# Will this change to a Trainium2 kernel pass its check?

The kernel runs 3 model parts in a row (whispe, codegen350, persimmon) on the 8 cores of one Trainium2 chip. It is written with Tile and Bass and kept as a source tree under src/, which a build step joins into one file. The check builds it, runs it in the instruction-level simulator with the race detector on, and compares the outputs with a reference. The source before the change passes.

## The change

~~~diff
--- a/src/common/attention.py
+++ b/src/common/attention.py
@@ -38,7 +38,7 @@
             for i in range(2):
                 out = rows[:, h, i * PARTS : (i + 1) * PARTS]
                 k.nc.tensor.matmul(out, lhsT=self.nmax[c][:, h, i : i + 1], rhs=k.consts.ident[:], start=True, stop=True)
-        k.nc.vector.tensor_copy(out=self.q[HEAD : HEAD + 1, :, at], in_=rows)
+        k.nc.scalar.copy(out=self.q[HEAD : HEAD + 1, :, at], in_=rows)
     def weights(self, c, h, pair):
         k, nc = self.k, self.k.nc
         ps = k.banks.f32(f"{self.tag}_st", self._next("st"))
--- a/src/schedule.py
+++ b/src/schedule.py
@@ -42,9 +42,9 @@
     for one in (w_qkv.load, w_out.load, w_hand.load, c_norm.load, c_hand.load, p_finish.load):
         one(k, group)
     k.nc.scalar.preload_act_table_set(EXP_SET)
-    k.stream.run(w_plan.LOADS)
+    k.stream.run(w_plan.LOADS[:3])
     k.stream.small(k.nc.sync, group)
-    k.stream.run(c_plan.LOADS)
+    k.stream.run(w_plan.LOADS[3:] + c_plan.LOADS)
     for one in (w_up.load, c_up.load, p_up.load):
         one(k)
     w_attend.prepare(k)
--- a/src/whispe/attend.py
+++ b/src/whispe/attend.py
@@ -17,7 +17,7 @@
     view = side.rearrange("p (s j t) -> p j s t", s=8, t=16)
     j = 2 * c if lead else 0
     return view[:, j : j + 2]
-def send(k, rows, n):
+def send(k, rows):
     src = k["w.mix"][:, 8 * rows.start : 8 * rows.stop]
     k.exchange.scatter(mixed(k, rows.start, rows.stop), src, "R p (S c) -> S p R c")
 def emitter(k, c):
@@ -27,33 +27,28 @@
             out=own, in0=mixed_rows.rearrange(split, s=8, t=16), in1=rec.rearrange(split, s=8, t=16), op=ALU.mult
         )
     return emit
-def scores(a, c):
-    for i in (2 * c, 2 * c + 1):
-        for h in range(2):
-            a.scores(i, h)
-            yield
+ORDER = """
+    s00 s01 v0 s02 v1 s03 v2 s10 m0 f00 s11 f01 v3 s12 f02 v4 s13 f03 v5 f04 f05
+    m1 f10 s20 f11 s21 a0 f12 s22 f13 s23 f14 f15 a1 lead
+    m2 f20 f21 f22 f23 f24 f25 a2 trail
+"""
 def run(k):
     a = k["w.att"]
     k.take("w.mix")
-    ahead = [scores(a, c) for c in range(3)]
-    for n, _ in enumerate(ahead[0]):
-        if n:
-            qkv.values(k, n - 1, 3 + n)
-    fills = [(h, pair) for pair in range(3) for h in range(2)]
-    def some(c, which):
-        for h, pair in fills[which]:
-            a.weights(c, h, pair)
-            if c < 2:
-                next(ahead[c + 1], None)
-    a.max_row(0)
-    some(0, slice(0, 2))
-    for c in range(3):
-        some(c, slice(2, 6))
-        if c < 2:
-            a.max_row(c + 1)
-            some(c + 1, slice(0, 2))
-        a.values(c, emitter(k, c))
-        if c == 1:
-            send(k, LEAD, 64)
-    send(k, TRAIL, 32)
+    for step in ORDER.split():
+        kind, (c, n) = step[0], (int(step[1]), int(step[-1])) if step[1].isdigit() else (0, 0)
+        if step == "lead":
+            send(k, LEAD)
+        elif step == "trail":
+            send(k, TRAIL)
+        elif kind == "s":
+            a.scores(2 * c + n // 2, n % 2)
+        elif kind == "v":
+            qkv.values(k, n, 3 + n % 3)
+        elif kind == "m":
+            a.max_row(c)
+        elif kind == "f":
+            a.weights(c, n % 2, n // 2)
+        else:
+            a.values(c, emitter(k, c))
 
--- a/src/whispe/qkv.py
+++ b/src/whispe/qkv.py
@@ -25,16 +25,14 @@
                 nc.scalar.activation(out=out[:64, h, cols], in_=ps[rows], func=ACT.Identity, bias=b[rows, :])
             else:
                 nc.vector.tensor_scalar(out=out[:64, h, cols], in0=ps[rows], scalar1=b[rows, :], scalar2=None, op0=ALU.add)
-def values(k, third, bank):
+def values(k, i, bank):
     nc, v, h = k.nc, k["w.v"], k["w.h"]
     ps = k.banks.f32("w_v", bank)
-    for n in range(2):
-        i, out = 2 * third + n, ps[:, 0, n * PARTS : (n + 1) * PARTS]
-        add_row(k, out, "w.bv", slice(0, PARTS), start=True, stop=False)
-        for kb in range(8):
-            nc.tensor.matmul(out, lhsT=h[:, kb, i * PARTS : (i + 1) * PARTS], rhs=k["w.wv"][:, kb, :], start=False, stop=kb == 7)
-    got = ps[:, 0, : 2 * PARTS].rearrange("p (i n) -> p i n", i=2)
-    at = slice(2 * third, 2 * third + 2)
-    nc.scalar.copy(out=v[:, 0, at, :64], in_=got[:, :, :64])
-    nc.scalar.copy(out=v[:, 1, at, 64:], in_=got[:, :, 64:])
+    out = ps[:, 0, :PARTS]
+    add_row(k, out, "w.bv", slice(0, PARTS), start=True, stop=False)
+    for kb in range(8):
+        nc.tensor.matmul(out, lhsT=h[:, kb, i * PARTS : (i + 1) * PARTS], rhs=k["w.wv"][:, kb, :], start=False, stop=kb == 7)
+    for head in range(2):
+        at = slice(64 * head, 64 * head + 64)
+        nc.scalar.copy(out=v[:, head, i, at], in_=out[:, at])
 
~~~

## Review

The change alters the copy engine in attention.py, the load order in schedule.py, the order of attention steps in whispe/attend.py and the values function in whispe/qkv.py. What do the unchanged lines of src/common/attention.py show about tiles, banks and engines?

~~~text
$ cat -n src/common/attention.py | sed -n '1,80p'
1	from src.common.types import ACT, ALU, AXIS, BF16, F32, PARTS
2	HEAD = 64
3	SCALE = 0.125
4	CHUNK = 256
5	class Attention:
6	    def __init__(self, k, tag, tokens, causal, banks):
7	        self.k, self.tag, self.tokens, self.causal, self.banks = k, tag, tokens, causal, dict(banks)
8	        self.q, self.kk, self.v, self.p = (k[f"{tag}.{x}"] for x in "qkvp")
9	        self.wide = 2 if tokens > 512 else 1
10	        self.turns = {"s": 0, "st": 0}
11	        self.nmax = {}
12	    def _next(self, ring):
13	        at = self.turns[ring]
14	        self.turns[ring] += 1
15	        return self.banks[ring][at % len(self.banks[ring])]
16	    def keys(self, c):
17	        return 2 * c + 2 if self.causal else self.tokens // PARTS
18	    def scores(self, i, h):
19	        k, nc = self.k, self.k.nc
20	        c, n = i // 2, self.tokens // self.wide
21	        if c not in self.nmax:
22	            self.nmax[c] = k.small.tile([PARTS, 2, 2], BF16, name=f"{self.tag}_nmax{c}", bufs=1)
23	        ps = k.banks.f32(f"{self.tag}_s", self._next("s"), self.wide)
24	        tile = slice(i * PARTS, (i + 1) * PARTS)
25	        live = min(n, PARTS * (i + 1)) if self.causal else n
26	        for b in range(self.wide):
27	            keys = slice(b * n, b * n + live)
28	            nc.tensor.matmul(ps[:, b, :live], lhsT=self.q[:, h, tile], rhs=self.kk[:, h, keys], start=True, stop=not self.causal)
29	        if self.causal:
30	            nc.tensor.matmul(ps[:, 0, tile], lhsT=k.consts.ident[:], rhs=k["k.mask_q"][:], start=False, stop=True)
31	        out = self.nmax[c][:, h, i % 2 : i % 2 + 1]
32	        nc.vector.tensor_reduce(out=out, in_=ps[:, :, :live], axis=AXIS.XY, op=ALU.max, negate=True)
33	    def max_row(self, c):
34	        k, at = self.k, slice(c * CHUNK, (c + 1) * CHUNK)
35	        ps = k.banks.f32(f"{self.tag}_row", self.banks["row"])
36	        rows = ps[HEAD : HEAD + 1, 0, :].rearrange("p (h n) -> p h n", h=2)
37	        for h in range(2):
38	            for i in range(2):
39	                out = rows[:, h, i * PARTS : (i + 1) * PARTS]
40	                k.nc.tensor.matmul(out, lhsT=self.nmax[c][:, h, i : i + 1], rhs=k.consts.ident[:], start=True, stop=True)
41	        k.nc.vector.tensor_copy(out=self.q[HEAD : HEAD + 1, :, at], in_=rows)
42	    def weights(self, c, h, pair):
43	        k, nc = self.k, self.k.nc
44	        ps = k.banks.f32(f"{self.tag}_st", self._next("st"))
45	        for n in range(2):
46	            i = 2 * pair + n
47	            lo = PARTS if self.causal and i == 2 * c + 1 else 0
48	            masked = self.causal and i >= 2 * c
49	            tile, at = slice(i * PARTS, (i + 1) * PARTS), ps[:, 0, CHUNK * n + lo : CHUNK * (n + 1)]
50	            queries = slice(c * CHUNK + lo, (c + 1) * CHUNK)
51	            nc.tensor.matmul(at, lhsT=self.kk[:, h, tile], rhs=self.q[:, h, queries], start=True, stop=not masked)
52	            if masked:
53	                nc.tensor.matmul(at[:, :PARTS], lhsT=k.consts.ident[:], rhs=k["k.mask_k"][:], start=False, stop=True)
54	        out = self.p[:, c % 2, h, 2 * pair : 2 * pair + 2, :].rearrange("p a n -> p (a n)")
55	        cut = CHUNK + PARTS if self.causal and pair == c else None
56	        if cut:
57	            nc.scalar.activation(out=out[:, :CHUNK], in_=ps[:, 0, :CHUNK], func=ACT.Exp, scale=SCALE)
58	            nc.scalar.activation(out=out[:, cut:], in_=ps[:, 0, cut:], func=ACT.Exp, scale=SCALE)
59	        else:
60	            nc.scalar.activation(out=out, in_=ps[:, 0, :], func=ACT.Exp, scale=SCALE)
61	    def values(self, c, emit):
62	        k, nc, last = self.k, self.k.nc, self.keys(c) - 1
63	        ps = k.banks.f32(f"{self.tag}_av", self.banks["av"])
64	        out = ps[:, 0, :].rearrange("p (h n) -> p h n", h=2)
65	        rec = k.small.tile([PARTS, CHUNK], F32, name=f"{self.tag}_rec")
66	        for h in range(2):
67	            for i in range(last + 1):
68	                lo = PARTS if self.causal and i == last else 0
69	                nc.tensor.matmul(
70	                    out[:, h, lo:], lhsT=self.v[:, h, i, :], rhs=self.p[:, c % 2, h, i, lo:], start=i == 0, stop=i == last
71	                )
72	        for h in range(2):
73	            mine, other = slice(HEAD * h, HEAD * h + HEAD), slice(HEAD - HEAD * h, PARTS - HEAD * h)
74	            nc.scalar.activation(out=rec[mine, :], in_=out[other, h, :], func=ACT.Ln)
75	        nc.scalar.activation(out=rec[:], in_=rec[:], func=ACT.Exp, scale=-1.0)
76	        for h in range(2):
77	            mine = slice(HEAD * h, HEAD * h + HEAD)
78	            emit(h, out[mine, h, :], rec[mine, :])
79	    def prepare(self):
80	        nc = self.k.nc
~~~

The lines showed that max_row copies one PSUM row into q row 64, that weights stores into p[c % 2], and that scores and weights each turn through a bank ring of their own, while max_row and values each use one fixed bank. What do the tile takes, bank numbers and emitter in src/whispe/attend.py look like in full?

~~~text
$ cat -n src/whispe/attend.py | sed -n '1,60p'
1	from src.common.attention import Attention
2	from src.common.landing import mixed
3	from src.common.types import ALU
4	from src.whispe import qkv
5	from src.whispe.config import LEAD, TOKENS, TRAIL
6	BANKS = {"s": (0, 2), "st": (4, 5), "av": 6, "row": 7}
7	def prepare(k):
8	    for x in "qkv":
9	        k.take(f"w.{x}")
10	    k.take("w.p")
11	    k.live["w.att"] = Attention(k, "w", TOKENS, False, BANKS)
12	    k["w.att"].prepare()
13	def owners(k, c):
14	    lead = c < 2
15	    n = 64 if lead else 32
16	    side = k["w.mix"][:, : 8 * 64] if lead else k["w.mix"][:, 8 * 64 :]
17	    view = side.rearrange("p (s j t) -> p j s t", s=8, t=16)
18	    j = 2 * c if lead else 0
19	    return view[:, j : j + 2]
20	def send(k, rows, n):
21	    src = k["w.mix"][:, 8 * rows.start : 8 * rows.stop]
22	    k.exchange.scatter(mixed(k, rows.start, rows.stop), src, "R p (S c) -> S p R c")
23	def emitter(k, c):
24	    def emit(h, mixed_rows, rec):
25	        own, split = owners(k, c)[64 * h : 64 * h + 64], "p (j s t) -> p j s t"
26	        k.nc.vector.tensor_tensor(
27	            out=own, in0=mixed_rows.rearrange(split, s=8, t=16), in1=rec.rearrange(split, s=8, t=16), op=ALU.mult
28	        )
29	    return emit
30	def scores(a, c):
31	    for i in (2 * c, 2 * c + 1):
32	        for h in range(2):
33	            a.scores(i, h)
34	            yield
35	def run(k):
36	    a = k["w.att"]
37	    k.take("w.mix")
38	    ahead = [scores(a, c) for c in range(3)]
39	    for n, _ in enumerate(ahead[0]):
40	        if n:
41	            qkv.values(k, n - 1, 3 + n)
42	    fills = [(h, pair) for pair in range(3) for h in range(2)]
43	    def some(c, which):
44	        for h, pair in fills[which]:
45	            a.weights(c, h, pair)
46	            if c < 2:
47	                next(ahead[c + 1], None)
48	    a.max_row(0)
49	    some(0, slice(0, 2))
50	    for c in range(3):
51	        some(c, slice(2, 6))
52	        if c < 2:
53	            a.max_row(c + 1)
54	            some(c + 1, slice(0, 2))
55	        a.values(c, emitter(k, c))
56	        if c == 1:
57	            send(k, LEAD, 64)
58	    send(k, TRAIL, 32)
~~~

The first lines did not show the schedule. What does src/schedule.py run, in which order, around w_plan.LOADS and stream.small?

~~~text
$ cat -n src/schedule.py | sed -n '1,80p'
1	from src.codegen350 import attend as c_attend
2	from src.codegen350 import config as c
3	from src.codegen350 import down as c_down
4	from src.codegen350 import ffn_up as c_up
5	from src.codegen350 import hand_over as c_hand
6	from src.codegen350 import norm_in as c_norm
7	from src.codegen350 import plan as c_plan
8	from src.codegen350 import qkv as c_qkv
9	from src.codegen350 import rotary as c_rotary
10	from src.common import landing
11	from src.common.norms import EXP_SET
12	from src.common.transpose import warm
13	from src.persimmon import down as p_down
14	from src.persimmon import ffn_up as p_up
15	from src.persimmon import finish as p_finish
16	from src.persimmon import fold as p_fold
17	from src.persimmon import norm_in as p_norm
18	from src.persimmon import plan as p_plan
19	from src.whispe import attend as w_attend
20	from src.whispe import config as w
21	from src.whispe import ffn_down as w_down
22	from src.whispe import ffn_up as w_up
23	from src.whispe import hand_over as w_hand
24	from src.whispe import norm_in as w_norm
25	from src.whispe import out_proj as w_out
26	from src.whispe import plan as w_plan
27	from src.whispe import qkv as w_qkv
28	STAGES = (
29	    "start", "w.norm", "w.qkv", "w.values", "w.attend", "w.out", "w.up", "w.down", "w.hand", "c.norm", "w.late", "c.qkv", 
30	    "c.attend", "c.up", "c.down", "w.last", "c.hand", "p.norm", "c.late", "p.up", "p.down", "p.finish", "end",
31	)
32	LEAD, TRAIL = range(4), range(4, 6)
33	C_LEAD, C_TRAIL = range(2, 4), range(2)
34	def shards():
35	    return {**w_plan.SHARDS, **c_plan.SHARDS, **p_plan.SHARDS}
36	def buffers(tables):
37	    weights = [*w_plan.WEIGHTS, *c_plan.WEIGHTS, *p_plan.WEIGHTS]
38	    return [*tables, *landing.BUFFERS, *weights, *w_plan.WORK, *c_plan.WORK, *p_plan.WORK]
39	def load(k):
40	    group = []
41	    w_norm.load(k)
42	    for one in (w_qkv.load, w_out.load, w_hand.load, c_norm.load, c_hand.load, p_finish.load):
43	        one(k, group)
44	    k.nc.scalar.preload_act_table_set(EXP_SET)
45	    k.stream.run(w_plan.LOADS)
46	    k.stream.small(k.nc.sync, group)
47	    k.stream.run(c_plan.LOADS)
48	    for one in (w_up.load, c_up.load, p_up.load):
49	        one(k)
50	    w_attend.prepare(k)
51	    k.take_rows("w.xl", w.MINE)
52	    k.consts.late()
53	def fold_weights(k, blocks):
54	    for fb in blocks:
55	        p_fold.weights(k, fb)
56	def behind_tile(k, j):
57	    if j:
58	        w_down.send(k, 0 if j == 1 else j, j + 1)
59	    if j < 3:
60	        p_fold.weights(k, 2 + j)
61	def nothing():
62	    pass
63	def run(k):
64	    w_norm.run(k, w_qkv.Projections(k).step)
65	    k.stream.run(p_plan.UP_LOADS)
66	    k.local_rows(k["w.xl"], k.ins["whispe_x"], w.TILES)
67	    c_rotary.load(k)
68	    p_norm.load(k)
69	    w_attend.run(k)
70	    k.consts.selectors()
71	    c_rotary.tables(k)
72	    w_out.prepare(k)
73	    fold = p_fold.Fold(k, 6)
74	    fold.step(4)
75	    w_out.project(k, w.LEAD, 2)
76	    fold.step(10)
77	    w_out.measure(k, w.LEAD)
78	    w_out.send(k, w.LEAD, 4, "e.h0", "w.hl0")
79	    w_out.keep(k, w.LEAD)
80	    w_out.project(k, w.TRAIL, 0)
~~~

The files showed that new values steps open banks 3, 4 and 5 where score tiles open banks 0 and 2 with width 2, that load runs the LOADS streams on one stream object, and that w.mix is taken before the attention steps. Where are the classes behind banks, stream, take, small and exchange defined?

~~~text
$ grep -rnE '^class |def (f32|bf16|take|take_rows|run|small|late|scatter|add_row|row)\b' src
src/schedule.py:63:def run(k):
src/common/params.py:18:def row(k, name, source, group):
src/common/params.py:22:def add_row(k, out, name, cols, **flags):
src/common/kit.py:3:class Kit:
src/common/kit.py:15:    def take(self, name):
src/common/kit.py:18:    def take_rows(self, name, used):
src/common/arena.py:6:class Buffer:
src/common/arena.py:35:class Arena:
src/common/arena.py:40:    def take(self, name):
src/common/banks.py:4:class Banks:
src/common/banks.py:7:    def f32(self, name, bank, count=1, parts=PARTS):
src/common/banks.py:12:    def bf16(self, name, bank, shape):
src/common/stream.py:5:class Load:
src/common/stream.py:9:class Stream:
src/common/stream.py:18:    def run(self, loads):
src/common/stream.py:26:    def small(self, queue, group):
src/common/consts.py:5:class Consts:
src/common/consts.py:22:    def late(self):
src/common/attention.py:5:class Attention:
src/common/ffn.py:7:class Up:
src/common/ffn.py:38:    def run(self):
src/common/exchange.py:3:class Exchange:
src/common/exchange.py:18:    def scatter(self, dst, src, pattern, after=None):
src/common/norms.py:28:class RowNorm:
src/whispe/ffn_down.py:3:def run(k, tiles, banks, then):
src/whispe/norm_in.py:39:def run(k, then):
src/whispe/attend.py:35:def run(k):
src/whispe/qkv.py:8:class Projections:
src/persimmon/down.py:4:def run(k):
src/persimmon/ffn_up.py:8:def run(k):
src/persimmon/fold.py:5:class Fold:
src/persimmon/finish.py:7:def run(k):
src/build.py:43:class Module:
src/codegen350/down.py:3:def run(k, j, bank):
~~~

Since the change runs weights steps before values steps v3 to v5, w.p may overwrite w.h. How does src/common/arena.py place buffers and order their reuse?

~~~text
$ cat -n src/common/arena.py | sed -n '1,80p'
1	from dataclasses import dataclass
2	from concourse import mybir
3	ALIGN = 64
4	LIMIT = 190 * 1024
5	@dataclass(frozen=True)
6	class Buffer:
7	    name: str
8	    shape: tuple
9	    dtype: object
10	    born: str
11	    dies: str
12	    @property
13	    def size(self):
14	        n = 4 if self.dtype == mybir.dt.float32 else 2
15	        for d in self.shape[1:]:
16	            n *= d
17	        return -(-n // ALIGN) * ALIGN
18	def pack(buffers, stages):
19	    at = {s: i for i, s in enumerate(stages)}
20	    placed, where = [], {}
21	    for b in buffers:
22	        lo, hi = at[b.born], at[b.dies]
23	        assert lo <= hi, f"{b.name} dies before it is born"
24	        busy = sorted((o, o + s) for o, s, l, h in placed if l <= hi and lo <= h)
25	        spot = 0
26	        for start, end in busy:
27	            if start - spot >= b.size:
28	                break
29	            spot = max(spot, end)
30	        assert spot + b.size <= LIMIT, f"{b.name}: no room at {spot} for {b.size} bytes"
31	        assert b.name not in where, f"{b.name} is listed twice"
32	        placed.append((spot, b.size, lo, hi))
33	        where[b.name] = spot
34	    return where
35	class Arena:
36	    def __init__(self, pool, buffers, stages):
37	        self.pool = pool
38	        self.buffers = {b.name: b for b in buffers}
39	        self.where = pack(buffers, stages)
40	    def take(self, name):
41	        b = self.buffers[name]
42	        return self.pool.tile(list(b.shape), b.dtype, offset=self.where[name], name=name.replace(".", "_"))
~~~

Which sizes and stages does src/whispe/plan.py, which src/schedule.py imports as w_plan, give for all of the Whisper buffers?

~~~text
$ cat -n src/whispe/plan.py | sed -n '1,70p'
1	from src.common.arena import Buffer
2	from src.common.stream import Load, blocked, tall, whole
3	from src.common.types import AXES, BF16
4	SHARDS = {
5	    "whispe_w_q": (None, AXES), "whispe_w_k": (None, AXES), "whispe_w_v": (None, AXES),
6	    "whispe_b_q": (AXES,), "whispe_b_k": (AXES,), "whispe_b_v": (AXES,),
7	    "whispe_w_up": (None, AXES), "whispe_b_up": (AXES,), "whispe_w_down": (AXES, None),
8	}
9	WEIGHTS = [
10	    Buffer("w.wq", (128, 8, 128), BF16, "start", "w.qkv"),
11	    Buffer("w.wk", (128, 8, 128), BF16, "start", "w.qkv"),
12	    Buffer("w.wv", (128, 8, 128), BF16, "start", "w.values"),
13	    Buffer("w.wo", (128, 8, 1024), BF16, "start", "w.out"),
14	    Buffer("w.wup", (128, 8, 512), BF16, "start", "w.late"),
15	    Buffer("w.wdn", (128, 4, 1024), BF16, "start", "w.late"),
16	]
17	WORK = [
18	    Buffer("w.x", (128, 6, 1024), BF16, "start", "w.norm"),
19	    Buffer("w.xl", (128, 1024), BF16, "start", "w.out"),
20	    Buffer("w.junk", (128, 1024), BF16, "start", "w.norm"),
21	    Buffer("w.h", (128, 8, 768), BF16, "w.norm", "w.values"),
22	    Buffer("w.q", (128, 2, 768), BF16, "start", "w.attend"),
23	    Buffer("w.k", (128, 2, 768), BF16, "start", "w.attend"),
24	    Buffer("w.v", (128, 2, 6, 128), BF16, "start", "w.attend"),
25	    Buffer("w.p", (128, 2, 2, 6, 256), BF16, "w.attend", "w.attend"),
26	    Buffer("w.mix", (128, 768), BF16, "w.attend", "w.out"),
27	    Buffer("w.hi", (128, 1024), BF16, "w.out", "w.last"),
28	    Buffer("w.lo", (128, 1024), BF16, "w.out", "w.last"),
29	    Buffer("w.z", (96, 1024), BF16, "w.out", "w.out"),
30	    Buffer("w.hl0", (128, 8, 64), BF16, "w.out", "w.late"),
31	    Buffer("w.hl1", (128, 8, 32), BF16, "w.out", "w.late"),
32	    Buffer("w.hid", (128, 4, 768), BF16, "w.up", "w.late"),
33	    Buffer("w.part", (128, 6, 1024), BF16, "w.down", "w.late"),
34	    Buffer("w.y", (128, 1024), BF16, "w.hand", "c.late"),
35	]
36	LOADS = [
37	    Load("w.wk", whole, blocked("whispe_w_k")),
38	    Load("w.wq", whole, blocked("whispe_w_q")),
39	    Load("w.wv", whole, blocked("whispe_w_v")),
40	    Load("w.wo", whole, tall("whispe_w_o")),
41	    Load("w.wup", whole, blocked("whispe_w_up")),
42	    Load("w.wdn", whole, tall("whispe_w_down")),
43	]
~~~

The arena packs buffers by stage, so w.h, which ends at w.values, and w.p, born at w.attend, may share bytes, while the change puts weights f00 to f03 ahead of v5. Open hazards: w.p over w.h, w.mix over w.h, bank 3 between scores and values, and the scalar copy. Which buffers are declared in src/?

~~~text
$ grep -rnE 'Buffer\(|BUFFERS|SHARDS =|WEIGHTS =|WORK =' src
src/main.py:14:    Buffer("k.ident", (128, 128), BF16, "start", "end"),
src/main.py:15:    Buffer("k.select", (128, 6, 96), BF16, "start", "end"),
src/main.py:16:    Buffer("k.swap", (128, 128), BF16, "start", "end"),
src/main.py:17:    Buffer("k.mask_q", (128, 128), BF16, "start", "end"),
src/main.py:18:    Buffer("k.mask_k", (128, 128), BF16, "start", "end"),
src/main.py:19:    Buffer("k.ones", (128, 512), BF16, "start", "end"),
src/main.py:20:    Buffer("k.rows", ROWS_SHAPE, BF16, "start", "end"),
src/schedule.py:38:    return [*tables, *landing.BUFFERS, *weights, *w_plan.WORK, *c_plan.WORK, *p_plan.WORK]
src/common/landing.py:3:BUFFERS = [
src/common/landing.py:4:    Buffer("e.mix", (128, 768), BF16, "start", "end"),
src/common/landing.py:5:    Buffer("e.h0", (128, 4096), BF16, "start", "end"),
src/common/landing.py:6:    Buffer("e.h1", (128, 2048), BF16, "start", "end"),
src/common/landing.py:7:    Buffer("e.got", (128, 6144), BF16, "start", "end"),
src/common/landing.py:15:    for b in BUFFERS:
src/common/landing.py:19:    return [k[b.name][:] for b in BUFFERS] + [k[name][:, :, :] for name in BOXES]
src/whispe/plan.py:4:SHARDS = {
src/whispe/plan.py:9:WEIGHTS = [
src/whispe/plan.py:10:    Buffer("w.wq", (128, 8, 128), BF16, "start", "w.qkv"),
src/whispe/plan.py:11:    Buffer("w.wk", (128, 8, 128), BF16, "start", "w.qkv"),
src/whispe/plan.py:12:    Buffer("w.wv", (128, 8, 128), BF16, "start", "w.values"),
src/whispe/plan.py:13:    Buffer("w.wo", (128, 8, 1024), BF16, "start", "w.out"),
src/whispe/plan.py:14:    Buffer("w.wup", (128, 8, 512), BF16, "start", "w.late"),
src/whispe/plan.py:15:    Buffer("w.wdn", (128, 4, 1024), BF16, "start", "w.late"),
src/whispe/plan.py:17:WORK = [
src/whispe/plan.py:18:    Buffer("w.x", (128, 6, 1024), BF16, "start", "w.norm"),
src/whispe/plan.py:19:    Buffer("w.xl", (128, 1024), BF16, "start", "w.out"),
src/whispe/plan.py:20:    Buffer("w.junk", (128, 1024), BF16, "start", "w.norm"),
src/whispe/plan.py:21:    Buffer("w.h", (128, 8, 768), BF16, "w.norm", "w.values"),
src/whispe/plan.py:22:    Buffer("w.q", (128, 2, 768), BF16, "start", "w.attend"),
src/whispe/plan.py:23:    Buffer("w.k", (128, 2, 768), BF16, "start", "w.attend"),
src/whispe/plan.py:24:    Buffer("w.v", (128, 2, 6, 128), BF16, "start", "w.attend"),
src/whispe/plan.py:25:    Buffer("w.p", (128, 2, 2, 6, 256), BF16, "w.attend", "w.attend"),
src/whispe/plan.py:26:    Buffer("w.mix", (128, 768), BF16, "w.attend", "w.out"),
src/whispe/plan.py:27:    Buffer("w.hi", (128, 1024), BF16, "w.out", "w.last"),
src/whispe/plan.py:28:    Buffer("w.lo", (128, 1024), BF16, "w.out", "w.last"),
src/whispe/plan.py:29:    Buffer("w.z", (96, 1024), BF16, "w.out", "w.out"),
src/whispe/plan.py:30:    Buffer("w.hl0", (128, 8, 64), BF16, "w.out", "w.late"),
src/whispe/plan.py:31:    Buffer("w.hl1", (128, 8, 32), BF16, "w.out", "w.late"),
src/whispe/plan.py:32:    Buffer("w.hid", (128, 4, 768), BF16, "w.up", "w.late"),
src/whispe/plan.py:33:    Buffer("w.part", (128, 6, 1024), BF16, "w.down", "w.late"),
(79 lines in all)
~~~

The arena gives each tile a fixed offset in a pool. What else is set up in src/main.py, that is the pools, tables and stages that decide the offsets and who lives where?

~~~text
$ cat -n src/main.py | sed -n '1,80p'
1	from concourse import mybir
2	from src import schedule
3	from src.common import landing
4	from src.common.arena import Arena, Buffer
5	from src.common.banks import Banks
6	from src.common.consts import Consts
7	from src.common.exchange import Exchange, open_exchange
8	from src.common.kit import Kit
9	from src.common.params import ROWS_SHAPE
10	from src.common.stream import Stream
11	from src.common.types import BF16
12	ORDERED = {mybir.EngineType.PE, mybir.EngineType.Activation, mybir.EngineType.DVE, mybir.EngineType.Pool}
13	TABLES = [
14	    Buffer("k.ident", (128, 128), BF16, "start", "end"),
15	    Buffer("k.select", (128, 6, 96), BF16, "start", "end"),
16	    Buffer("k.swap", (128, 128), BF16, "start", "end"),
17	    Buffer("k.mask_q", (128, 128), BF16, "start", "end"),
18	    Buffer("k.mask_k", (128, 128), BF16, "start", "end"),
19	    Buffer("k.ones", (128, 512), BF16, "start", "end"),
20	    Buffer("k.rows", ROWS_SHAPE, BF16, "start", "end"),
21	]
22	def input_shard_spec():
23	    return schedule.shards()
24	def tile_stack_whispe_codegen350_persimmon_kernel(tc, ins, outs):
25	    with tc.sbuf_pool(name="arena", bufs=1) as sbuf, tc.sbuf_pool(name="small", bufs=2) as small, tc.psum_pool(name="banks", bufs=1) as psum:
26	        k = Kit(tc, tc.nc, ins, outs, Arena(sbuf, schedule.buffers(TABLES), schedule.STAGES), Banks(psum), small)
27	        k.stream = Stream(k)
28	        with open_exchange(tc, landing.allocate(k), landing.SENDS) as handle, tc.manual_schedule(engines=ORDERED):
29	            k.exchange = Exchange(k, handle)
30	            k.consts = Consts(k)
31	            schedule.load(k)
32	            schedule.run(k)
~~~

The printed buffer list breaks off inside the Whisper plan. The order in src/schedule.py line 38 puts weights of all three models ahead of work. Which buffers do the codegen350 plan weights and work declare, with size and stages?

~~~text
$ grep -rnE 'Buffer\(|Load\(|=' src/codegen350/plan.py
4:SHARDS = {
9:WEIGHTS = [
10:    Buffer("c.wq", (128, 8, 128), BF16, "start", "c.qkv"),
11:    Buffer("c.wk", (128, 8, 128), BF16, "start", "c.qkv"),
12:    Buffer("c.wv", (128, 8, 128), BF16, "start", "c.qkv"),
13:    Buffer("c.wo", (128, 1024), BF16, "start", "c.late"),
14:    Buffer("c.wup", (128, 8, 512), BF16, "start", "c.late"),
15:    Buffer("c.wdn", (128, 4, 1024), BF16, "start", "c.late"),
16:    Buffer("c.cos", (128, 512), BF16, "start", "c.qkv"),
17:    Buffer("c.sin", (128, 512), BF16, "start", "c.qkv"),
19:WORK = [
20:    Buffer("c.angle", (128, 2, 4, 16), BF16, "start", "w.attend"),
21:    Buffer("c.wide", (128, 2, 4, 128), BF16, "w.attend", "w.attend"),
22:    Buffer("c.z", (64, 1024), BF16, "c.norm", "c.norm"),
23:    Buffer("c.hl", (128, 8, 64), BF16, "c.norm", "c.attend"),
24:    Buffer("c.raw", (128, 3, 512), BF16, "c.qkv", "c.qkv"),
25:    Buffer("c.turn", (128, 4, 512), BF16, "c.qkv", "c.qkv"),
26:    Buffer("c.q", (128, 2, 512), BF16, "w.late", "c.late"),
27:    Buffer("c.k", (128, 2, 512), BF16, "w.late", "c.late"),
28:    Buffer("c.v", (128, 2, 4, 128), BF16, "w.late", "c.late"),
29:    Buffer("c.p", (128, 2, 2, 4, 256), BF16, "c.attend", "c.late"),
30:    Buffer("c.mix", (128, 512), BF16, "c.attend", "c.late"),
31:    Buffer("c.hid", (128, 4, 512), BF16, "c.up", "c.late"),
32:    Buffer("c.part", (128, 4, 1024), BF16, "c.down", "c.late"),
33:    Buffer("c.y", (128, 1024), BF16, "w.late", "p.finish"),
35:LOADS = [
36:    Load("c.wq", whole, blocked("codegen350_w_q")),
37:    Load("c.wk", whole, blocked("codegen350_w_k")),
38:    Load("c.wv", whole, blocked("codegen350_w_v")),
39:    Load("c.wup", whole, blocked("codegen350_w_up")),
40:    Load("c.wo", whole, lambda ins: ins["codegen350_w_o"][:, :]),
41:    Load("c.wdn", whole, tall("codegen350_w_down")),
~~~

The buffers of the third model come last in src/schedule.py line 38 but its weights come before w.h and w.p. Which buffers does src/persimmon/plan.py declare, with size and stages?

~~~text
$ grep -rnE 'Buffer\(|Load\(|=' src/persimmon/plan.py
4:SHARDS = {"persimmon_w_up": (None, AXES), "persimmon_b_up": (AXES,), "persimmon_w_down": (AXES, None)}
5:WEIGHTS = [
6:    *(Buffer(f"p.wup{i}", (128, 4, 1024), BF16, "w.qkv", "p.up") for i in range(4)),
7:    *(Buffer(f"p.wdn{i}", (128, 2, 2048), BF16, ("w.up", "c.qkv")[i // 2], "p.down") for i in range(4)),
9:WORK = [
10:    Buffer("p.z", (64, 1024), BF16, "p.norm", "p.norm"),
11:    Buffer("p.zl", (128, 8, 32), BF16, "p.norm", "p.up"),
12:    Buffer("p.row", (1, 1024), F32, "c.qkv", "c.qkv"),
13:    Buffer("p.part2", (128, 1024), BF16, "w.up", "c.norm"),
14:    Buffer("p.relu", (128, 2, 256), F32, "p.up", "p.up"),
15:    Buffer("p.hid", (128, 8, 256), BF16, "p.up", "p.down"),
16:    Buffer("p.part", (128, 2, 2048), BF16, "p.down", "p.finish"),
17:    Buffer("p.y", (64, 2048), BF16, "p.finish", "p.finish"),
20:    half, first = i // 2, 4 * (i % 2)
22:        rows = ins["persimmon_w_up"].rearrange("(h p k) n -> h p k n", h=2, k=8)
24:    return Load(f"p.wup{i}", whole, source)
26:    return Load(f"p.wdn{i}", whole, lambda ins: ins["persimmon_w_down"].rearrange("(m p) n -> p m n", p=128)[:, 2 * i : 2 * i + 2, :])
27:UP_LOADS = [_up(i) for i in range(4)]
28:DOWN_LOADS = [_down(i) for i in range(4)]
~~~

By the printed sizes w.h lies right behind w.xl and has 8*768*2, or 12288 bytes; w.p has 2*2*6*256*2, or 12288 bytes, and first fits into the gap w.h leaves. Both occupy the same bytes. What do the docs say about tiles with an offset that overlap?

~~~text
$ grep -rnE 'offset=|same bytes|overlap.*tile|tile.*overlap|another tensor|stale' docs
(library or docs, not printed)
~~~

The docs grep pointed to docs/trainium-docs/programming-models/02-tile.md lines 48 to 65, the section on tile offsets, which the hit says adds waits and can stop the compile. What exactly waits for what when w.p is written while w.h still has readers to come?

~~~text
$ cat -n docs/trainium-docs/programming-models/02-tile.md | sed -n '44,72p'
(library or docs, not printed)
~~~

The docs lines showed that a tile's first write waits for the last use of tiles written earlier on its bytes. What does the check report for the kernel in which f00 precedes v5?

## Verdict

1. The change puts weights f00 to f03 ahead of values v5. Before, the three values calls, the readers of w.h here, preceded the first weights.
2. plan.py ends w.h at w.values and starts w.p at w.attend, so pack may share bytes. At w.h's stages w.h lies behind tables, landing, weights and w.xl, with 8*768*2 = 12288 bytes. w.p needs 2*2*6*256*2 = 12288; the gap left by w.wq, w.wk and w.wv is 3*2048 = 6144, so w.p first fits where w.h lay.
3. Tile makes the first write of w.p wait for the last use of w.h. That write is the scalar Exp of f00 (attention.py line 60); the last use is the matmul of v5.
4. main.py keeps PE and Activation in program order. f02 comes before v5 on PE, and its matmul reuses bank 4 (ring 4, 5), which the Exp of f00 must read first. Exp f00 waits for v5, v5 stands behind f02, f02 waits for Exp f00: a cycle.
5. Closed: w.mix is first written at a0, after v5; m0 to m2 follow their scores; f20 follows a0.
6. Bank 3 shared by scores and values gets Tile's waits, likely harmless; the scalar copy of rows is likely harmless too. The cycle weighs most.

Forecast: deadlock.

## The check

~~~text
tile_stack_whispe_codegen350_persimmon.py: 42 modules, 1293 lines
E   concourse.bass_interp.DeadlockException: Deadlock detected!
E   Tile w_p_223 (needed by I-561, InstActivation from src/common/attention.py:60) is waiting for a slot of tag 'offset=133760 bytes=12288 bufs=1 align_bytes=32' of pool 'arena' (bufs=1); all of that tag's slots are held by w_h_247.
E   Tile w_st_586 (needed by I-587, InstMatmult from src/common/attention.py:51) is waiting for a slot of tag 'offset=8192 bytes=2048 bufs=1 align_bytes=32' of pool 'banks' (bufs=1); all of that tag's slots are held by w_st_558.
E   If the tiles on a line above must be live at the same time, raise bufs= for their tag or give some of them another tag.
E   If tiles on the same bytes must be live at the same time, give one of them other bytes, for example with offset= or a larger ring window.
Core 0 deadlocked waiting for tile slot w_p_223 (space=SB, bytes=1572864, tag=Some("offset=133760 bytes=12288 bufs=1 align_bytes=32_arena_95")) in I-561
Core 0 deadlocked waiting for tile slot w_st_586 (space=PSUM, bytes=262144, tag=Some("offset=8192 bytes=2048 bufs=1 align_bytes=32_banks_101")) in I-587
(cores stuck: [0]; every core's waits and its program are in check.log)
1 failed
~~~

## Finding the cause

The check reported a build deadlock: w_p at offset 133760 waits on w_h, and w_st waits on an earlier w_st. That agrees with the cycle worked out from the arena, plan and attention lines. Does the kernel pass once the plan keeps w.h alive through w.attend, so that w.p gets other bytes?

The message names w_p, needed by the Exp at src/common/attention.py line 60, waiting for w_h at offset 133760, and w_st, needed by the matmul at line 51, waiting for the earlier w_st in bank 4, offset 8192. src/whispe/plan.py ends w.h at w.values and starts w.p at w.attend, so the arena gives both the same 12288 bytes. The new ORDER in src/whispe/attend.py puts f00 to f03 before v5, whose matmuls still read w.h. Exp f00 waits for v5, v5 follows f02 on PE, which main.py keeps in program order, and f02 needs the bank that Exp f00 must free. The plan was not adjusted to the order that ORDER sets.

~~~diff
--- a/src/whispe/plan.py
+++ b/src/whispe/plan.py
@@ -18,7 +18,7 @@
     Buffer("w.x", (128, 6, 1024), BF16, "start", "w.norm"),
     Buffer("w.xl", (128, 1024), BF16, "start", "w.out"),
     Buffer("w.junk", (128, 1024), BF16, "start", "w.norm"),
-    Buffer("w.h", (128, 8, 768), BF16, "w.norm", "w.values"),
+    Buffer("w.h", (128, 8, 768), BF16, "w.norm", "w.attend"),
     Buffer("w.q", (128, 2, 768), BF16, "start", "w.attend"),
     Buffer("w.k", (128, 2, 768), BF16, "start", "w.attend"),
     Buffer("w.v", (128, 2, 6, 128), BF16, "start", "w.attend"),
~~~

The build likely succeeds and the check likely passes. The arena places w.p at 155264, behind w.v, and ends it at 167552, below the limit of 194560; c.angle moves behind it. The first weights then no longer wait for v5, and the new order stays as it is.

~~~text
tile_stack_whispe_codegen350_persimmon.py: 42 modules, 1293 lines
Relative error of output 0 in the simulator: 3.464e-03
Relative error of output 1 in the simulator: 4.918e-03
Relative error of output 2 in the simulator: 5.756e-03
1 passed
~~~

## Why

In src/whispe/plan.py, w.h ended at w.values and w.p began at w.attend, so the arena put both at offset 133760. The new ORDER in src/whispe/attend.py places f00 to f03 before v5, whose matmuls still read w.h. The Exp of f00 writes w.p and waits for w.h; the matmul of f02 needs bank 4, which that Exp reads; v5 stands behind f02 on PE, an engine of the manual schedule in src/main.py. The build stopped, naming w_p held up by w_h and w_st by an earlier w_st. With only w.h extended to w.attend in the plan, the check passed.

In these runs, the build failed with weights steps ahead of the last reads of w.h on shared bytes, and the check passed with those reads first or with w.p on other bytes.

Read before the verdict: src/common/attention.py:1-80, src/whispe/attend.py:1-60, src/schedule.py:1-80, src/common/arena.py:1-80, src/whispe/plan.py:1-70, src/main.py:1-80, docs/trainium-docs/programming-models/02-tile.md:44-72.
